# Will this change to a Trainium2 kernel pass its check?

The kernel runs 3 model parts in a row (pe, gru, lumina) on the 8 cores of one Trainium2 chip. It is written with Tile and Bass and kept as a source tree under src/, which a build step joins into one file. The check builds it, runs it in the instruction-level simulator with the race detector on, and compares the outputs with a reference. The source before the change passes.

## The change

~~~diff
--- a/src/lumina/mod.py
+++ b/src/lumina/mod.py
@@ -5,11 +5,10 @@
 def vector(k, which, c=0, count=1):
     at = KC * which + c
     return k.sb.l_mod[:, :, :].rearrange("p r j -> p (r j)")[:, at : at + count]
-def condition(k, batch, bank, free):
+def condition(k, batch, bank):
     nc, sb = k.nc, k.sb
     ps = sb.bank_bf(bank)[:, 0:KC]
     batch.done(k.pe)
-    k.pe.after(*free)
     k.act.after(k.pe, k.pe.mark(nc.tensor.transpose(ps, sb.v_cond[:, :], sb.k_ident[0:KC, 0:KC])))
     nc.scalar.copy(sb.l_c1[:, :], ps)
     k.pool.after(k.act, k.act.mark(nc.scalar.activation(out=sb.l_th[:, :], in_=ps, func=ACT.Tanh, scale=0.5)))
--- a/src/pe/attention.py
+++ b/src/pe/attention.py
@@ -5,8 +5,8 @@
 BANKS_NARROW, BANKS_WIDE, BANKS_FIRST = banks.of("max")[:1], banks.of("max")[1:2], banks.of("max_first")[::2]
 BANKS_SCORE, BANKS_OUT, BANKS_EARLY = banks.of("score"), banks.of("out"), banks.of("tile")[:2]
 JOBS = [(j, h) for j in range(len(CHUNKS)) for h in range(2)]
-WAIT, SPARE = 2, 11
-EARLY = 2
+WAIT, SPARE = -3, 11
+EARLY = 1
 LATER = (1, 3)
 class State:
     def __init__(self, k, p):
--- a/src/pe/first.py
+++ b/src/pe/first.py
@@ -52,7 +52,7 @@
         for part in project.product(self.k, self.p, n, which, line):
             part()
     def values(self, n, line):
-        project.turn_values(self.k, self.p, n, (self.k.pool, self.k.silu))
+        project.turn_values(self.k, self.p, n, (self.k.act, self.tables[2]))
         project.values(self.k, self.p, n, line)
     def spread(self, *which):
         sb, c = self.k.sb, CHUNKS[LOCAL]
@@ -77,7 +77,8 @@
         k.cols = vectors.turn(k, self.loads.late, project.BANK_SPARE)
     def condition(self):
         k = self.k
-        k.silu = mod.condition(k, self.loads.cond, project.BANK_SPARE, (k.act, max(self.tables.values())))
+        k.silu = mod.condition(k, self.loads.cond, project.BANK_SPARE)
+        self.angles.copied = k.act.n
         tables.use(k, tables.ATTENTION)
 def run(k, loads):
     f = First(k, loads)
@@ -97,64 +98,66 @@
     f.send(1, k.act)
     f.sums(2, 0, 1)
     f.root(2)
-    f.bias()
+    f.condition()
     f.scale(1)
     f.turn(1)
     f.keep(1)
     f.scale(2)
     f.turn(2)
     f.keep(2)
+    f.bias()
     f.gain()
     f.blank(2)
     f.spread()
     warm(k, project.BANK_SPARE, 3)
+    f.table()
+    f.spread(0)
     f.ready(0)
     f.product(0, K)
-    f.table()
-    f.spread(0)
     f.product(0, Q)
     f.angled(0, K)
+    f.table(0)
     f.product(0, V, k.dve)
     f.angled(0, Q)
-    f.table(0)
     f.spread(1)
+    f.blank(3, 4, 5, 6, 7)
     f.summed(0, K, k.act)
     f.summed(0, Q, k.dve)
     f.table(1)
-    f.condition()
-    f.blank(3, 4, 5, 6, 7)
     f.ready(1)
     f.product(1, K)
     f.product(1, Q)
     f.angled(1, K)
     f.summed(1, K, k.act)
     f.angled(1, Q)
+    f.product(1, V, k.dve)
     f.summed(1, Q, k.dve)
     f.blank(8, 9)
     consts.load_minus(k, loads.minus)
     vectors.load_late(k, loads.late)
-    s = attention.begin(k, f.p, f.n)
-    for part in project.product(k, f.p, 1, V, parts=4):
-        s.early(k, 1)
-        part()
     f.ready(2)
     f.product(2, K)
-    s.early(k, 1)
+    p = f.p
+    calls = lambda which, bank, free: project.product(k, p, 2, which, None, 4, bank, free)
+    part = calls(Q, project.BANKS_PRODUCT[V], lambda: p.raw[1, V])
+    s = attention.begin(k, p, f.n)
+    for i in range(2):
+        s.early(k, 1)
+        part[i]()
     f.angled(2, K)
+    part[2]()
+    part[3]()
     f.summed(2, K, k.act)
     loads.minus.done(k.pe)
-    s.early(k, 3)
+    s.early(k, 2)
     f.values(0, k.act)
     f.values(1, k.act)
-    p = f.p
     def queries():
         f.angled(2, Q)
         k.pe.after(*p.values[2])
         f.summed(2, Q, k.dve, project.BANK_SPARE)
-    calls = lambda which, bank, free: project.product(k, p, 2, which, None, 4, bank, free)
-    none = lambda: None
-    p.beside = (*calls(Q, project.BANKS_PRODUCT[V], lambda: p.raw[1, V]), none)
-    p.late = (*calls(V, project.BANK_SPARE, lambda: p.values[1]), lambda: f.values(2, k.act), queries)
+    p.beside = (*calls(V, project.BANK_SPARE, lambda: p.values[1]), lambda: None)
+    p.late = (lambda: f.values(2, k.act), lambda: None, queries)
     p.vectors = f.vectors
     return p, s
 
--- a/src/pe/layer.py
+++ b/src/pe/layer.py
@@ -17,12 +17,9 @@
     loads = Loads(k)
     k.x.open(k.pool, k.sb.x_open)
     consts.load(k, loads.consts)
-    load.x_and_weights(k, loads.x, loads.qkv)
     vectors.load_early(k, loads.early)
     tables.use(k, tables.GATES)
-    loads.qkv.done(k.sp)
-    load.angles(k, loads.angles)
-    load.condition(k, loads.cond)
+    load.x_and_weights(k, loads)
     return loads
 def run(k):
     nc, sb = k.nc, k.sb
--- a/src/pe/load.py
+++ b/src/pe/load.py
@@ -5,15 +5,15 @@
     x = k.ins["pe_x"][:, :]
     by_slot, by_block = x.rearrange("(i c b) d -> c b i d", c=CORES, b=16), x.rearrange("(i c b) d -> c i b d", c=CORES, b=16)
     return [by_slot[c, :, 0:8] for c in range(CORES)], [by_block[c, 8:10] for c in range(CORES)]
-def x_and_weights(k, tiles, weights):
-    block = lambda t: tiles[t].load(k.nc.sync, k.sb.pe_x[:, t - 1], k.ins["pe_x"][(7 + t) * P : (8 + t) * P, :])
-    weight = lambda i, name: weights.load(k.nc.sync, k.sb.w_qkv[:, i], k.ins[name][:, :].rearrange("(p k) n -> p k n", k=8))
-    tiles[0].load_own(k.nc.sync, k.sb.pe_xo[:, 0], own_rows(k)[0])
-    block(1)
-    block(2)
-    weight(1, "pe_w_k")
-    weight(0, "pe_w_q")
-    weight(2, "pe_w_v")
+def x_and_weights(k, loads):
+    loads.x[0].load_own(k.nc.sync, k.sb.pe_xo[:, 0], own_rows(k)[0])
+    loads.x[0].done(k.sp)
+    for t in (1, 2):
+        loads.x[t].load(k.nc.sync, k.sb.pe_x[:, t - 1], k.ins["pe_x"][(7 + t) * P : (8 + t) * P, :])
+    angles(k, loads.angles)
+    loads.cond.load(k.nc.sync, k.sb.v_cond[:, :], vectors.rows_of(k.ins["lumina_cond"]))
+    for i, name in ((1, "pe_w_k"), (0, "pe_w_q"), (2, "pe_w_v")):
+        loads.qkv.load(k.nc.sync, k.sb.w_qkv[:, i], k.ins[name][:, :].rearrange("(p k) n -> p k n", k=8))
 def last_rows(k, batch):
     batch.load_own(k.nc.sync, k.sb.pe_xo[0:32, 1], own_rows(k)[1])
 def angles(k, batch):
@@ -21,8 +21,6 @@
         src = k.ins[name][:, :]
         batch.load(k.nc.sync, k.sb.pe_angn2[:, i], src[1024:1280].rearrange("(t p) d -> p t d", p=P))
         batch.load(k.nc.sync, k.sb.pe_angn[:, i].rearrange("p t d -> p (t d)"), src[0:1024].rearrange("(p t) d -> p (t d)", t=8))
-def condition(k, batch):
-    batch.load(k.nc.sync, k.sb.v_cond[:, :], vectors.rows_of(k.ins["lumina_cond"]))
 def output_weights(k):
     src = k.ins["pe_w_o"][:, :].rearrange("(k p) n -> p k n", p=128)
     return [(f"w_o{i}", k.sb.w_o[:, 4 * i : 4 * i + 4], src[:, 4 * i : 4 * i + 4]) for i in range(2)]
~~~

## Review

The change touches src/pe/first.py most heavily, reordering the condition, table, bias and values steps. What is the definition of each helper in the unchanged file?

~~~text
$ cat -n src/pe/first.py | sed -n '1,80p'
1	from src.common import banks, consts, rope, tables, vectors
2	from src.common.warm import warm
3	from src.lumina import mod
4	from src.pe import attention, norm, project
5	from src.pe.config import CHUNKS, GATHERED, LOCAL, ORDER, by_block
6	from src.pe.project import K, Q, V
7	IDLE = (4, 1, 1)
8	BANKS_TILE = banks.of("tile")
9	def blank(k, i):
10	    sb, j, h = k.sb, i // 2 % 2, i % 2
11	    cols = slice(640 * j, 640 * j + 640)
12	    part, value = ((sb.pe_qa[64:128, h, cols], 0.0), (sb.pe_ka[64:128, h, cols], 1.0), (sb.pe_va[:, 5 * h : 5 * h + 5, 64:192], 1.0))[i // 4]
13	    k.pool.after(k.pool, k.pool.n)
14	    return k.pool.chain(k.nc.gpsimd.memset(part, value))
15	def gathered(table, cols):
16	    src, out = cols.rearrange("p (t i c h) -> p i c h t", t=8, i=8, c=8), []
17	    for i in GATHERED:
18	        first, blocks, at, n, _, _ = CHUNKS[i]
19	        dst = table[:, at : at + n].rearrange("p (c i h t) -> p i c h t", c=8, i=blocks, t=8)
20	        out.append((dst, src[:, first : first + blocks]))
21	    return out
22	class First:
23	    def __init__(self, k, loads):
24	        self.k, self.loads, self.n, self.p = k, loads, norm.Norm(), project.Chunks()
25	        self.angles, self.fold, self.make, self.tables = rope.Tables(k.sb.pe_angx, project.BANK_SPARE), project.Fold(), {}, {}
26	    def sums(self, t, *halves):
27	        norm.sums(self.k, self.n, t, self.loads.x[t], halves)
28	    def root(self, t):
29	        norm.root(self.k, self.n, t)
30	    def blank(self, *parts):
31	        for i in parts:
32	            self.p.blank = blank(self.k, i)
33	    def scale(self, t):
34	        norm.scale(self.k, self.n, t)
35	    def turn(self, t):
36	        norm.turn(self.k, self.n, t, BANKS_TILE[t], project.BANK_SPARE, IDLE[t])
37	    def send(self, i, line):
38	        norm.send(self.k, self.n, i, BANKS_TILE[norm.OWN], line)
39	    def keep(self, t):
40	        norm.keep(self.k, self.n, t, BANKS_TILE[t])
41	    def early(self):
42	        self.vector = vectors.turn_early(self.k, self.loads.early, project.BANKS_PRODUCT[V])
43	    def bias(self):
44	        project.fold_bias(self.k, self.fold, self.loads.qkv, self.vector)
45	    def gain(self):
46	        project.fold_gain(self.k, self.fold, self.vector)
47	    def ready(self, n):
48	        for pair in self.fold.scaled:
49	            self.k.pe.after(*pair)
50	        norm.ready(self.k, self.n, self.k.pe, ORDER[n])
51	    def product(self, n, which, line=None):
52	        for part in project.product(self.k, self.p, n, which, line):
53	            part()
54	    def values(self, n, line):
55	        project.turn_values(self.k, self.p, n, (self.k.pool, self.k.silu))
56	        project.values(self.k, self.p, n, line)
57	    def spread(self, *which):
58	        sb, c = self.k.sb, CHUNKS[LOCAL]
59	        tables = (sb.pe_cosT, sb.pe_sinT)
60	        self.loads.angles.done(self.k.pool)
61	        if which:
62	            jobs = [(sb.pe_angn[:, a], lambda cols, a=a: gathered(tables[a], cols)) for a in which]
63	        else:
64	            jobs = [(sb.pe_angn2[:, a], lambda cols, a=a: [(by_block(tables[a], c), cols.rearrange("p (i c b) -> p i c b", c=8, b=16))]) for a in range(2)]
65	        self.make[which] = self.angles.spread(self.k, jobs)
66	    def table(self, *which):
67	        mark = self.make[which]()
68	        for n in (1, 2) if which else (0,):
69	            self.tables[n] = mark
70	    def angled(self, n, which):
71	        project.angled(self.k, self.p, n, self.tables[n], which)
72	    def summed(self, n, which, line, bank=None):
73	        project.summed(self.k, self.p, n, which, line, bank)
74	    def vectors(self):
75	        k = self.k
76	        self.p.turns[2, Q].hold(k.pe)
77	        k.cols = vectors.turn(k, self.loads.late, project.BANK_SPARE)
78	    def condition(self):
79	        k = self.k
80	        k.silu = mod.condition(k, self.loads.cond, project.BANK_SPARE, (k.act, max(self.tables.values())))
~~~

Lines 1 to 80 showed the helpers; project.BANK_SPARE serves rope.Tables, norm turn, condition and the late vectors, so shared banks are a hazard. The change assigns to the copied attribute of rope.Tables. Hazards so far: the spare bank under condition and warm; semaphore counts; engine order; load order. What does Tables.spread wait on and write?

~~~text
$ cat -n src/common/rope.py | sed -n '1,60p'
1	from src.common.names import P
2	class Tables:
3	    def __init__(self, wide, bank):
4	        self.wide, self.bank, self.turned, self.copied = wide, bank, 0, 0
5	    def spread(self, k, jobs):
6	        nc, at = k.nc, 0
7	        k.pool.after(k.pe, self.turned)
8	        for angles, _ in jobs:
9	            n = angles.shape[1]
10	            src = angles.unsqueeze(3).broadcast_to([P, n, 32, 2])
11	            for half in range(2):
12	                spread = k.pool.mark(nc.gpsimd.tensor_copy(self.wide[:, at : at + n, half], src))
13	            at += n
14	        return lambda: self.turn(k, jobs, spread)
15	    def turn(self, k, jobs, spread):
16	        nc, sb, at = k.nc, k.sb, 0
17	        k.pe.after(k.pool, spread)
18	        k.pe.after(k.act, self.copied)
19	        ps, todo = sb.bank_bf(self.bank), []
20	        for angles, copies in jobs:
21	            n = angles.shape[1]
22	            for t in range(at, at + n):
23	                src = self.wide[:, t].rearrange("p h i two -> p (h i two)")
24	                inst = nc.tensor.transpose(ps[:, t * P : (t + 1) * P], src, sb.k_ident[:, :])
25	            todo += copies(ps[:, at * P : (at + n) * P])
26	            at += n
27	        self.turned = k.pe.mark(inst)
28	        k.act.after(k.pe, self.turned)
29	        for dst, src in todo:
30	            self.copied = k.act.mark(nc.scalar.copy(dst, src))
31	        return self.copied
32	class Turn:
33	    def __init__(self, raw, turned, read):
34	        self.raw, self.turned, self.read = raw, turned, read
35	    def hold(self, line):
36	        for pair in self.read:
37	            line.after(*pair)
38	def products(k, raw, raw_mark, cos, sin, t1, t2, free):
39	    k.dve.after(*raw_mark)
40	    k.dve.after(k.pe, free)
41	    k.nc.vector.tensor_mul(t1, raw, cos)
42	    return k.dve.mark(k.nc.vector.tensor_mul(t2, raw, sin))
43	def add(k, mark, bank, n, t1, t2, outs):
44	    nc, sb = k.nc, k.sb
45	    ps = sb.bank(bank)[:, 0:n]
46	    k.pe.after(k.dve, mark)
47	    nc.tensor.matmul(ps, lhsT=sb.k_ident[:, :], rhs=t1, start=True, stop=False)
48	    turned = k.pe.mark(nc.tensor.matmul(ps, lhsT=sb.k_turn[:, :], rhs=t2, start=False, stop=True))
49	    read = []
50	    for rows, dst, line in outs:
51	        line.after(k.pe, turned)
52	        read.append((line, line.mark((nc.scalar.copy if line is k.act else nc.vector.tensor_copy)(dst, ps[rows]))))
53	    return Turn(mark, turned, read)
~~~

Lines 17 and 18 make k.pe wait for the pool spread and for k.act at copied before transposing into the bank, and line 7 makes k.pool wait for turned. In src/lumina/mod.py, what does condition place on each engine after its transpose?

~~~text
$ cat -n src/lumina/mod.py | sed -n '1,50p'
1	from src.common import banks, vectors
2	from src.common.names import ACT, P
3	from src.lumina.config import GAIN_A, GAIN_M, KC, SHIFT_A
4	BANK = banks.of("mod")
5	def vector(k, which, c=0, count=1):
6	    at = KC * which + c
7	    return k.sb.l_mod[:, :, :].rearrange("p r j -> p (r j)")[:, at : at + count]
8	def condition(k, batch, bank, free):
9	    nc, sb = k.nc, k.sb
10	    ps = sb.bank_bf(bank)[:, 0:KC]
11	    batch.done(k.pe)
12	    k.pe.after(*free)
13	    k.act.after(k.pe, k.pe.mark(nc.tensor.transpose(ps, sb.v_cond[:, :], sb.k_ident[0:KC, 0:KC])))
14	    nc.scalar.copy(sb.l_c1[:, :], ps)
15	    k.pool.after(k.act, k.act.mark(nc.scalar.activation(out=sb.l_th[:, :], in_=ps, func=ACT.Tanh, scale=0.5)))
16	    k.pool.chain(nc.gpsimd.tensor_mul(sb.l_c0[:, :], sb.l_th[:, :], sb.l_c1[:, :]))
17	    k.pool.chain(nc.gpsimd.tensor_add(sb.l_c0[:, :], sb.l_c0[:, :], sb.l_c1[:, :]))
18	    return k.pool.chain(nc.gpsimd.tensor_scalar_mul(sb.l_silu[:, :], sb.l_c0[:, :], 0.5))
19	def chunk(k, j, silu):
20	    nc, sb = k.nc, k.sb
21	    k.pe.after(k.pool, silu)
22	    for i in range(3):
23	        k.stream.wait(k.pe, f"l_mod{i}")
24	    for c in range(KC):
25	        inst = nc.tensor.matmul(sb.bank(BANK)[:, j : j + 1], lhsT=sb.l_w_mod[:, c, j * P : (j + 1) * P], rhs=sb.l_silu[:, c : c + 1], start=(c == 0), stop=(c == KC - 1))
26	    return inst
27	def columns(k, silu, blocks):
28	    for j in blocks:
29	        inst = chunk(k, j, silu)
30	    return k.pe.mark(inst)
31	def keep(k, mark):
32	    k.dve.after(k.pe, mark)
33	    return k.dve.mark(k.nc.vector.tensor_add(k.sb.l_modown[:, :], k.sb.bank(BANK)[:, 0:9], vectors.col(k, "lumina_b_mod", 0, 9)))
34	def send(k, read, past):
35	    for line, m in (*past, (k.dve, read)):
36	        k.pool.after(line, m)
37	    k.x.gather("mod", k.sb.l_mod[:, :, :], k.sb.l_modown[:, :])
38	def gains(k):
39	    nc, sb = k.nc, k.sb
40	    k.x.arrived(k.dve, "mod")
41	    nc.vector.tensor_copy(sb.l_sh[:, :], vector(k, SHIFT_A, 0, KC))
42	    nc.vector.tensor_scalar_add(sb.l_g1[:, :], vector(k, GAIN_A, 0, KC), 1.0)
43	    return k.dve.mark(nc.vector.tensor_scalar_add(sb.l_g2[:, :], vector(k, GAIN_M, 0, KC), 1.0))
~~~

Lines 11 to 18 of mod.condition show that free was the wait of k.pe before the transpose into the spare bank, while batch.done remains. The move puts it after root(2). Which engines and banks do sums, root, scale, turn, send and keep use in src/pe/norm.py?

~~~text
$ cat -n src/pe/norm.py | sed -n '1,75p'
1	from src.common import consts
2	from src.common.names import ALU, CORES, P
3	from src.common.warm import warm
4	from src.pe.config import CHUNKS, EPS, GATHERED, KC, LOCAL
5	OWN, LAST = 0, (1, 2)
6	class Norm:
7	    def __init__(self):
8	        self.sums, self.stats, self.roots, self.rows, self.turned, self.copied = {}, {}, {}, {}, {}, {}
9	def rows_of(k, t):
10	    return k.sb.pe_x[:, t - 1] if t else k.sb.pe_xo[:, 0]
11	def sums(k, s, t, x_batch, halves):
12	    x_batch.done(k.dve)
13	    for half in halves:
14	        s.sums[t] = k.dve.mark(k.nc.vector.bn_stats(k.sb.v_st[:, t, half], rows_of(k, t)[:, 512 * half : 512 * half + 512]))
15	def root(k, s, t):
16	    nc, sb, rs = k.nc, k.sb, k.sb.v_rs[:, t : t + 1]
17	    k.dve.after(k.dve, s.sums[t])
18	    s.stats[t] = k.dve.mark(nc.vector.bn_aggr(sb.v_mv[:, t], sb.v_st[:, t].rearrange("p a b -> p (a b)")))
19	    k.pool.after(k.dve, s.stats[t])
20	    k.pool.chain(nc.gpsimd.tensor_scalar_add(rs, sb.v_mv[:, t, 1:2], EPS))
21	    s.roots[t] = k.pool.mark(consts.inverse_root(k, rs, 1))
22	def scale(k, s, t):
23	    nc, sb = k.nc, k.sb
24	    k.dve.after(k.pool, s.roots[t])
25	    k.dve.after(k.dve, s.stats[t])
26	    s.rows[t] = k.dve.mark(
27	        nc.vector.tensor_scalar(out=sb.pe_hn[:, t], in0=rows_of(k, t), scalar1=sb.v_mv[:, t, 0:1], scalar2=sb.v_rs[:, t : t + 1], op0=ALU.subtract, op1=ALU.mult)
28	    )
29	def turned_rows(k, bank):
30	    return k.sb.bank_bf(bank).rearrange("p (k t) -> p k t", k=KC)
31	def turn(k, s, t, bank, spare, idle):
32	    ps = turned_rows(k, bank)
33	    warm(k, spare, idle)
34	    k.pe.after(k.dve, s.rows[t])
35	    for c in range(KC):
36	        inst = k.nc.tensor.transpose(ps[:, c], k.sb.pe_hn[:, t, c:1024:KC], k.sb.k_ident[:, :])
37	    s.turned[t] = k.pe.mark(inst)
38	def send(k, s, i, bank, line):
39	    nc, sb = k.nc, k.sb
40	    line.after(k.pe, s.turned[OWN])
41	    if i:
42	        line.after(*s.copied[OWN, i - 1])
43	    copy = nc.scalar.copy if line is k.act else nc.vector.tensor_copy
44	    first, blocks = CHUNKS[i][:2]
45	    src = turned_rows(k, bank).rearrange("p k (b i) -> p k i b", i=8)[:, :, first : first + blocks]
46	    s.copied[OWN, i] = line, line.mark(copy(sb.pe_hs[:, i].rearrange("p k (i b) -> p k i b", b=16), src))
47	    k.pool.after(*s.copied[OWN, i])
48	    k.x.gather(f"h{i}", inputs(k, i).rearrange("p r k t -> p r (k t)"), sb.pe_hs[:, i].rearrange("p k t -> p (k t)"))
49	def keep(k, s, t, bank):
50	    _, blocks, _, _, _, _ = CHUNKS[LOCAL]
51	    dst = k.sb.pe_hT2[:, :, :].rearrange("p k (c i b) -> p k i c b", c=CORES, i=blocks)[:, :, t - LAST[0]]
52	    k.act.after(k.pe, s.turned[t])
53	    s.copied[t] = k.act, k.act.mark(k.nc.scalar.copy(dst, turned_rows(k, bank).rearrange("p k (c b) -> p k c b", b=16)))
54	def inputs(k, i):
55	    return (k.sb.pe_hT0, k.sb.pe_hT1)[i][:, :, :, :]
56	def columns(k, i, c):
57	    return inputs(k, i)[:, :, c] if i in GATHERED else k.sb.pe_hT2[:, c]
58	def ready(k, s, line, i):
59	    if i in GATHERED:
60	        k.x.arrived(line, f"h{i}")
61	    for t in () if i in GATHERED else LAST:
62	        line.after(*s.copied[t])
~~~

norm.turn at lines 31 to 36 runs warm on the spare bank ahead of its wait for s.rows, and after the move turn(1) follows condition while k.act may still read that bank. What does warm write?

~~~text
$ grep -rnE . src/common/warm.py
1:def warm(k, bank, count):
2:    rhs = k.sb.k_mats[:, :, :].rearrange("p a b -> p (a b)")
3:    for _ in range(count):
4:        k.nc.tensor.matmul(k.sb.bank(bank), lhsT=k.sb.k_ident[:, :], rhs=rhs, start=True, stop=True)
~~~

warm at src/common/warm.py:3 to 4 writes the full bank with no wait, so condition followed by turn(1) may overwrite what k.act reads. Whether after, mark and chain carry any hidden ordering is open: where are they defined in src/?

~~~text
$ grep -rnE 'def (after|mark|chain|bank|bank_bf|done|use|of|wait|load|load_own|ordered|start|pe|act)\(|^class ' src
src/main.py:11:class Kern:
src/pe/first.py:22:class First:
src/pe/norm.py:6:class Norm:
src/pe/output.py:6:class Own:
src/pe/layer.py:10:class Loads:
src/pe/layer.py:16:def start(k):
src/pe/mlp.py:59:class RowsOf:
src/pe/project.py:8:class Fold:
src/pe/project.py:33:class Chunks:
src/pe/attention.py:11:class State:
src/gru/output.py:4:class Output:
src/gru/layer.py:16:class Entry:
src/gru/layer.py:35:class Early:
src/gru/steps.py:8:class Steps:
src/common/arena.py:16:class Arena:
src/common/arena.py:31:    def bank(self, first, count=1):
src/common/arena.py:33:    def bank_bf(self, first, count=1):
src/common/banks.py:65:def of(name):
src/common/lines.py:2:class Line:
src/common/lines.py:8:    def mark(self, inst):
src/common/lines.py:12:    def chain(self, inst):
src/common/lines.py:16:    def after(self, line, value):
src/common/lines.py:20:class Batch:
src/common/lines.py:23:    def load(self, engine, out, in_):
src/common/lines.py:27:    def load_own(self, engine, out, by_rank):
src/common/lines.py:31:    def done(self, line):
src/common/stream.py:2:class Stream:
src/common/stream.py:25:    def wait(self, line, key):
src/common/tables.py:5:def use(k, name):
src/common/results.py:3:class Rows:
src/common/consts.py:22:def load(k, batch):
src/common/rope.py:2:class Tables:
src/common/rope.py:32:class Turn:
src/common/exchange.py:5:class Exchange:
src/common/softmax.py:2:class Pass:
src/build.py:43:class Module:
src/build.py:158:def load(name):
src/lumina/layer.py:8:class Angles:
src/lumina/fold.py:6:class Fold:
~~~

The grep lists Line at src/common/lines.py:2 and Batch at line 20. Does after place a wait at once on the engine, does mark increment one semaphore per line, and does Batch.done count all loads queued so far?

~~~text
$ cat -n src/common/lines.py | sed -n '1,45p'
1	from src.common.cores import arms
2	class Line:
3	    def __init__(self, tc, engine, name):
4	        self.e, self.name = engine, name
5	        self.sem = tc.alloc_semaphore(f"line_{name}")
6	        self.n = 0
7	        self.seen = {}
8	    def mark(self, inst):
9	        inst.then_inc(self.sem, 1)
10	        self.n += 1
11	        return self.n
12	    def chain(self, inst):
13	        value = self.mark(inst)
14	        self.after(self, value)
15	        return value
16	    def after(self, line, value):
17	        if value and self.seen.get(line.name, 0) < value:
18	            self.e.wait_ge(line.sem, value)
19	            self.seen[line.name] = value
20	class Batch:
21	    def __init__(self, tc, name):
22	        self.name, self.sem, self.n = name, tc.alloc_semaphore(f"batch_{name}"), 0
23	    def load(self, engine, out, in_):
24	        engine.dma_start(out=out, in_=in_).then_inc(self.sem, 16)
25	        self.n += 16
26	        return self
27	    def load_own(self, engine, out, by_rank):
28	        for _, rank in arms(engine):
29	            engine.dma_start(out=out, in_=by_rank[rank]).then_inc(self.sem, 16)
30	        self.n += 16
31	    def done(self, line):
32	        if line.seen.get(self.name, 0) < self.n:
33	            line.e.wait_ge(self.sem, self.n)
34	            line.seen[self.name] = self.n
~~~

Lines 8 to 19 show that mark only increments and after only emits wait_ge at the current place, so lines alone do not order warm after the k.act reads. A second open matter is where the spare bank lies. Which physical bank does banks.of return for spare, tile, pair, q, k, v, max, score and out?

~~~text
$ cat -n src/common/banks.py | sed -n '1,75p'
1	from src.common.stages import STAGES
2	ROWS = (
3	    ("tile", (0, 1, 4), "start", "qkv", ()),
4	    ("q", (2,), "start", "qkv", ()),
5	    ("k", (3,), "start", "qkv", ()),
6	    ("pair", (4, 5), "start", "qkv", ("tile",)),
7	    ("v", (6,), "start", "qkv", ()),
8	    ("spare", (7,), "start", "qkv", ()),
9	    ("max", (0, 1, 2), "att", "att", ()),
10	    ("max_first", (1, 2, 3, 4), "att", "att", ("max",)),
11	    ("score", (3, 4, 5), "att", "att", ("max_first",)),
12	    ("out", (6, 7), "att", "att", ()),
13	    ("own", (1, 2), "att", "att", ("max", "max_first")),
14	    ("mod", (0,), "att", "att", ("max",)),
15	    ("wo", (0, 1, 2, 3), "wo", "wo", ()),
16	    ("norm_b", (0, 1), "wo", "wo", ("wo",)),
17	    ("wo_b", (6,), "wo", "wo", ()),
18	    ("norm", (4, 5), "wo", "wo", ()),
19	    ("warm_wo", (3,), "wo", "wo", ("wo",)),
20	    ("up", (0, 1, 2, 3, 6, 7, 4, 5), "up", "up", ()),
21	    ("down", (0, 1, 2, 3), "down", "down", ()),
22	    ("rows0", (4, 7), "gru_out", "gru_out", ()),
23	    ("gate_rx", (0, 1), "gru", "gru", ()),
24	    ("gate_z", (2, 3), "gru", "gru", ()),
25	    ("gate_h", (4,), "gru", "gru", ()),
26	    ("state", (5, 6), "down", "gru", ()),
27	    ("warm_gru", (7,), "gru", "gru", ()),
28	    ("shift", (7, 3), "gru", "gru", ("gate_z", "warm_gru")),
29	    ("angles", (1,), "gru", "gru", ("gate_rx",)),
30	    ("late", (1, 3), "gru", "gru_out", ("gate_rx", "gate_z", "shift", "angles")),
31	    ("norm_x", (0, 2), "gru_out", "l_in", ()),
32	    ("rows1_late", (5,), "gru_out", "l_in", ()),
33	    ("down_last", (5,), "l_in", "l_in", ("rows1_late",)),
34	    ("warm_in", (3,), "l_in", "l_in", ()),
35	    ("pack", (0, 1, 2), "l_qkv", "l_qkv", ()),
36	    ("mean", (3, 4), "l_qkv", "l_qkv", ()),
37	    ("rows0_last", (5,), "l_qkv", "l_qkv", ()),
38	    ("l_v", (6, 7), "l_qkv", "l_qkv", ()),
39	    ("l_score", (0, 1, 2), "l_att", "l_att", ()),
40	    ("l_max", (3, 4, 5), "l_att", "l_att", ()),
41	    ("l_out", (3, 4, 5), "l_att", "l_att", ("l_max",)),
42	    ("l_row", (6, 7), "l_att", "l_att", ()),
43	    ("warm_att", (7,), "l_att", "l_att", ("l_row",)),
44	    ("early", (7,), "l_att", "l_att", ("l_row", "warm_att")),
45	    ("part", (0, 1, 2, 6), "l_wo", "l_wo", ()),
46	    ("sum", (7, 0), "l_wo", "l_wo", ("part",)),
47	    ("rows1_early", (2,), "l_wo", "l_wo", ("part",)),
48	    ("l_norm", (3, 4), "l_wo", "l_wo", ()),
49	    ("warm_wo2", (5,), "l_wo", "l_wo", ()),
50	    ("gate", (0, 2), "l_ff", "l_ff", ()),
51	    ("gated", (1, 6), "l_ff", "l_ff", ()),
52	    ("part2", (3, 4, 5, 7), "l_down", "l_down", ()),
53	    ("sum2", (0, 6), "l_down", "l_down", ()),
54	    ("rows2", (1, 2), "l_down", "l_down", ()),
55	)
56	def checked(rows):
57	    stage, table = STAGES.index, {}
58	    for i, (name, banks, first, last, _) in enumerate(rows):
59	        for other, others, a, b, _ in rows[:i]:
60	            meet = stage(first) <= stage(b) and stage(a) <= stage(last) and set(banks) & set(others)
61	            assert not meet or other in rows[i][4], (other, name)
62	        table[name] = banks
63	    return table
64	TABLE = checked(ROWS)
65	def of(name):
66	    banks = TABLE[name]
67	    return banks[0] if len(banks) == 1 else banks
~~~

banks.py line 8 puts spare in bank 7 alone during start to qkv. Besides the bank-7 warm hazard, where is tables.use called in src/, and where is a tile_critical section opened?

~~~text
$ grep -rnE 'tables\.use|def use|GATES|ATTENTION|k\.nc\.scalar\.load|seen|tile_critical|critical' src
src/pe/first.py:81:        tables.use(k, tables.ATTENTION)
src/pe/layer.py:22:    tables.use(k, tables.GATES)
src/pe/layer.py:60:    tables.use(k, tables.GELU)
src/pe/layer.py:63:    tables.use(k, tables.GATES)
src/gru/layer.py:33:    tables.use(k, tables.ATTENTION)
src/gru/steps.py:6:GATES = {"r": slice(0, 1), "z": slice(1, 2), "n": slice(2, 3), "r n": slice(0, 3, 2)}
src/gru/steps.py:12:    cols = GATES[gates]
src/schedule.py:59:        tables.use(k, tables.SILU)
src/common/sections.py:9:    with k.tc.tile_critical(name=name, done=done):
src/common/lines.py:7:        self.seen = {}
src/common/lines.py:17:        if value and self.seen.get(line.name, 0) < value:
src/common/lines.py:19:            self.seen[line.name] = value
src/common/lines.py:32:        if line.seen.get(self.name, 0) < self.n:
src/common/lines.py:34:            line.seen[self.name] = self.n
src/common/stream.py:32:        if line.seen.get(name, 0) < value:
src/common/stream.py:34:            line.seen[name] = value
src/common/tables.py:1:ATTENTION = "natural_log_exp_and_others"
src/common/tables.py:3:GATES = "sigmoid_and_others"
src/common/tables.py:5:def use(k, name):
src/common/exchange.py:39:        if line.seen.get(key, 0) < value:
src/common/exchange.py:41:            line.seen[key] = value
src/common/exchange.py:46:            if line.seen.get(name, 0) < count:
src/common/exchange.py:48:                line.seen[name] = count
src/build.py:175:    def needs(a, b, seen):  # whether loading a needs b loaded first
src/build.py:176:        seen.add(a)
src/build.py:177:        return any(x == b or (x not in seen and needs(x, b, seen)) for x in LOADED[a].strong - {a})
~~~

The grep located tile_critical at src/common/sections.py:9. A deadlock is also open: how does EARLY drive src/pe/attention.py?

~~~text
$ cat -n src/pe/attention.py | sed -n '1,80p'
1	from src.common import banks, softmax
2	from src.common.names import AXIS, P
3	from src.pe.config import CHUNKS, ORDER, SCALE, TILES
4	PIECES = ((0, 512), (512, 768))
5	BANKS_NARROW, BANKS_WIDE, BANKS_FIRST = banks.of("max")[:1], banks.of("max")[1:2], banks.of("max_first")[::2]
6	BANKS_SCORE, BANKS_OUT, BANKS_EARLY = banks.of("score"), banks.of("out"), banks.of("tile")[:2]
7	JOBS = [(j, h) for j in range(len(CHUNKS)) for h in range(2)]
8	WAIT, SPARE = 2, 11
9	EARLY = 2
10	LATER = (1, 3)
11	class State:
12	    def __init__(self, k, p):
13	        self.p = p
14	        self.narrow, self.wide, self.wide_first = (softmax.Pass(slots) for slots in (BANKS_NARROW, BANKS_WIDE, BANKS_FIRST))
15	        self.score_ring, self.early_ring = softmax.Pass(BANKS_SCORE), softmax.Pass(BANKS_EARLY)
16	        self.rows, self.scored, self.weighed, self.inverse, self.divided = {}, {}, {}, {}, {}
17	        self.first, self.maxes, row = [], [], None
18	        for i, job in enumerate(JOBS):
19	            first, second, finish = max_units(k, self, job, i < EARLY)
20	            self.first += first if i < EARLY else []
21	            units = second if i < EARLY else [unit for pair in zip(first, second) for unit in pair]
22	            at = 0 if i == 1 else 2
23	            self.maxes += [*units[:at], *([row] if row else []), *units[at:]]
24	            row = finish
25	        self.maxes += [lambda: None, row]
26	    def early(self, k, count):
27	        for _ in range(count):
28	            self.first.pop(0)()
29	def max_units(k, s, job, early):
30	    sb, nc = k.sb, k.nc
31	    j, h = job
32	    _, _, t0, n, _, _ = CHUNKS[j]
33	    tiles = n // P
34	    m, marks = sb.pe_m1[:, h, 0:tiles], []
35	    def unit(t, i):
36	        k0, width = PIECES[i]
37	        if (t, i) == (0, 0):
38	            s.p.turns[ORDER.index(j), 0].hold(k.pe)
39	        ring = ((s.early_ring if early else s.narrow), (s.wide if s.score_ring.count else s.wide_first))[i]
40	        softmax.max_unit(k, ring, sb.pe_qa[:, h, t0 + t * P : t0 + (t + 1) * P], sb.pe_ka[:, h], k0, width, sb.pe_m2[:, h, t, i : i + 1])
41	        if (t, i) == (tiles - 1, 1):
42	            k.dve.after(*ring.read[ring.count - 1])
43	            marks.append(k.dve.mark(nc.vector.reduce_max(out=m, in_=sb.pe_m2[:, h, 0:tiles], axis=AXIS.X)))
44	    def finish():
45	        s.rows[job] = k.act, softmax.max_rows(k, m, marks[0], tiles, s.narrow, sb.pe_qa[64:65, h, t0 : t0 + n], k.act)
46	    return [lambda t=t: unit(t, 0) for t in range(tiles)], [lambda t=t: unit(t, 1) for t in range(tiles)], finish
47	def units_of(job):
48	    tiles = 512 // CHUNKS[job[0]][3]
49	    return [(job, t, tiles) for t in range(0, TILES, tiles)]
50	def score(k, s, job, t, tiles):
51	    sb, (j, h) = k.sb, job
52	    _, _, t0, n, _, _ = CHUNKS[j]
53	    probs = (sb.pe_PT0, sb.pe_PT1)[h]
54	    if t == 0:
55	        k.pe.after(*s.rows[job])
56	    free = (k.pe, s.weighed.get((j - 1, h, t + tiles - 1)))
57	    keys = [sb.pe_ka[:, h, u * P : (u + 1) * P] for u in range(t, t + tiles)]
58	    s.scored[job, t] = softmax.score_unit(k, s.score_ring, sb.pe_qa[:, h, t0 : t0 + n], keys, n, SCALE, probs[:, t : t + tiles, 0:n], free)
59	def value(k, s, job, t, tiles):
60	    sb, (j, h) = k.sb, job
61	    n = CHUNKS[j][3]
62	    probs = (sb.pe_PT0, sb.pe_PT1)[h]
63	    if t == 0:
64	        k.pe.after(k.dve, s.divided.get((j - 1, h)))
65	    for u in range(t, t + tiles):
66	        s.weighed[j, h, u] = softmax.value_unit(k, sb.bank(BANKS_OUT[h])[:, 0:n], sb.pe_va[:, u, h * P : h * P + P], probs[:, u, 0:n], s.scored[job, t], u == 0, u == TILES - 1)
67	def invert(k, s, job):
68	    sb, (j, h) = k.sb, job
69	    n = CHUNKS[j][3]
70	    mine, sums = softmax.halves(h == 1)
71	    k.act.after(k.pe, s.weighed[j, h, TILES - 1])
72	    k.act.after(k.dve, s.divided.get((j - 1, h)))
73	    k.act.chain(softmax.log(k, sb.pe_ln[mine, 0:n], sb.bank(BANKS_OUT[h])[sums, 0:n]))
74	    s.inverse[job] = k.act.mark(softmax.inverse(k, sb.pe_rl[mine, 0:n], sb.pe_ln[mine, 0:n]))
75	def divide(k, s, job):
76	    sb, (j, h) = k.sb, job
77	    _, _, _, n, each, own = CHUNKS[j]
78	    mine = softmax.halves(h == 1)[0]
79	    src = sb.bank(BANKS_OUT[h])[mine, 0:n].rearrange("p (c w) -> p c w", w=each)
80	    rec = sb.pe_rl[mine, 0:n].rearrange("p (c w) -> p c w", w=each)
~~~

With EARLY at 1 the four pops match the CHUNKS tile count only if chunk 0 has 512 columns. A memory hazard remains: where do l_c0, l_c1, l_th, l_silu and v_cond lie and from which stage?

~~~text
$ grep -rnE '"(l_c0|l_c1|l_th|l_silu|v_cond|l_c[0-9]|v_st|pe_hn|pe_angx|v_rs|v_mv|pe_angn2?|pe_x|pe_xo|pe_vb)"|STAGES =|CHUNKS =|ORDER,? ?=|ORDER =|LOCAL' src
src/pe/first.py:5:from src.pe.config import CHUNKS, GATHERED, LOCAL, ORDER, by_block
src/pe/first.py:58:        sb, c = self.k.sb, CHUNKS[LOCAL]
src/pe/norm.py:4:from src.pe.config import CHUNKS, EPS, GATHERED, KC, LOCAL
src/pe/norm.py:50:    _, blocks, _, _, _, _ = CHUNKS[LOCAL]
src/pe/config.py:8:CHUNKS = ((0, 4, 0, 512, 64, 0), (4, 4, 512, 512, 64, 64), (8, 2, 1024, 256, 32, 128))
src/pe/config.py:9:GATHERED, LOCAL = (0, 1), 2
src/pe/config.py:10:ORDER = (LOCAL, *GATHERED)
src/pe/plan.py:12:    ("pe_xo", DN_TAIL_AT, (P, 2, 1024), BF, "start", "att"),
src/pe/plan.py:13:    ("pe_hn", DN_HEAD_AT, (P, 3, 1024), BF, "start", "qkv"),
src/pe/plan.py:14:    ("pe_x", DN_HEAD_AT + 6144, (P, 2, 1024), BF, "start", "qkv"),
src/pe/plan.py:16:    ("pe_angx", DN_HEAD_AT + 12288, (P, 8, 2, 32, 2), BF, "start", "qkv"),
src/pe/plan.py:17:    ("pe_vb", DN_HEAD_AT + 14336, (P, 2, 512), BF, "start", "qkv"),
src/pe/plan.py:32:    ("v_cond", A0 + 54272, (12, P), BF, "start", "qkv"),
src/pe/plan.py:33:    ("pe_angn", A0 + 52224, (P, 2, 8, 32), BF, "start", "qkv"),
src/pe/plan.py:34:    ("pe_angn2", A0 + 53248, (P, 2, 2, 32), BF, "start", "qkv"),
src/pe/load.py:5:    x = k.ins["pe_x"][:, :]
src/pe/load.py:9:    block = lambda t: tiles[t].load(k.nc.sync, k.sb.pe_x[:, t - 1], k.ins["pe_x"][(7 + t) * P : (8 + t) * P, :])
src/common/stages.py:1:STAGES = ("start", "qkv", "att", "wo", "up", "down", "gru", "gru_out", "l_in", "l_qkv", "l_att", "l_wo", "l_ff", "l_down", "end")
src/common/vectors.py:23:    ("v_st", 1600, (P, 3, 2, 6), F32, "start", "end"),
src/common/vectors.py:24:    ("v_mv", 1760, (P, 3, 2), F32, "start", "end"),
src/common/vectors.py:25:    ("v_rs", 3840, (P, 3), F32, "start", "end"),
src/lumina/plan.py:13:    ("l_silu", 3264, (P, 12), BF, "start", "wo"),
src/lumina/plan.py:18:    ("l_th", 3776, (P, 12), F32, "start", "gru"),
src/lumina/plan.py:19:    ("l_c0", 3872, (P, 12), F32, "start", "gru"),
src/lumina/plan.py:20:    ("l_c1", 1280, (P, 12), F32, "start", "gru"),
src/lumina/plan.py:64:    ("l_c2", V0 + 28160, (P, 12, 32), F32, "l_down", "l_down"),
src/lumina/plan.py:68:AFTER_TRUNK = ("l_recv", "l_h2all", "l_PT", "l_lnr", "l_rl", "l_m2", "l_send", "l_x2", "l_x2b", "l_c", "l_sq2", "l_rstd", "l_h2", "l_hid", "l_sg", "l_c2", "l_y", "l_yn", "g_yT")
src/lumina/plan.py:74:    "k_mats", "l_mod", "l_recv", "l_x2", "l_h2all", "l_w_gate", "l_w_up", "l_w_down", "l_sg", "l_hid", "l_send", "l_c2", "l_y", "l_yn",
~~~

l_c0, l_c1, l_th and l_silu begin at start and v_cond holds to qkv, so those placements do not bar the move; l_c1 shows 12 columns. Last open deadlock matter: which waits do softmax.max_unit and max_rows place with the pass rings, now that job 1's narrow units run on the narrow ring after the early ring?

~~~text
$ grep -rnE . src/common/softmax.py
1:from src.common.names import ACT, AXIS, P
2:class Pass:
3:    def __init__(self, banks):
4:        self.banks, self.count, self.written, self.read = banks, 0, {}, {}
5:    def take(self, k):
6:        u = self.count
7:        self.count += 1
8:        if u >= len(self.banks):
9:            k.pe.after(*self.read[u - len(self.banks)])
10:        return u, self.banks[u % len(self.banks)]
11:def max_unit(k, ring, q, keys, k0, n, out):
12:    nc = k.nc
13:    u, bank = ring.take(k)
14:    ps = k.sb.bank(bank, -(-n // 512))
15:    for at in range(0, n, 512):
16:        m = min(512, n - at)
17:        inst = nc.tensor.matmul(ps[:, at : at + m], lhsT=q, rhs=keys[:, k0 + at : k0 + at + m], start=True, stop=True)
18:    ring.written[u] = k.pe.mark(inst)
19:    k.dve.after(k.pe, ring.written[u])
20:    ring.read[u] = (k.dve, k.dve.mark(nc.vector.reduce_max(out=out, in_=ps[:, 0:n], axis=AXIS.X)))
21:def max_rows(k, m, mark, count, ring, q_row, copier):
22:    nc = k.nc
23:    u, bank = ring.take(k)
24:    ps = k.sb.bank(bank)[64:65, 0 : count * P]
25:    k.pe.after(k.dve, mark)
26:    for i in range(count):
27:        inst = nc.tensor.matmul(ps[:, i * P : (i + 1) * P], lhsT=m[:, i : i + 1], rhs=k.sb.k_minus[:, :], start=True, stop=True)
28:    ring.written[u] = k.pe.mark(inst)
29:    copier.after(k.pe, ring.written[u])
30:    copy = nc.scalar.copy if copier is k.act else nc.vector.tensor_copy
31:    ring.read[u] = (copier, copier.mark(copy(q_row, ps)))
32:    return ring.read[u][1]
33:def score_unit(k, ring, q, keys, n, scale, probs, probs_free):
34:    nc = k.nc
35:    u, bank = ring.take(k)
36:    ps = k.sb.bank(bank)[:, 0 : len(keys) * n].rearrange("p (t n) -> p t n", n=n)
37:    for t, tile in enumerate(keys):
38:        inst = nc.tensor.matmul(ps[:, t], lhsT=tile, rhs=q, start=True, stop=True)
39:    ring.written[u] = k.pe.mark(inst)
40:    k.act.after(k.pe, ring.written[u])
(52 lines in all)
~~~

softmax.py:8-9 makes k.pe wait for a slot's former read within the same Pass; the first use of a slot carries no ring wait, so the rings alone do not order the early ring against the others on banks 0 and 1. What does the check report for bank 7, where warm follows condition with no wait on k.act?

## Verdict

1. The change moves condition from after table(1) to between root(2) and scale(1), and drops its free wait.
2. condition (src/lumina/mod.py:13-15) transposes on k.pe into bank 7 (src/common/banks.py:8). k.act then reads the first 12 columns twice, in copy and Tanh.
3. Before, turns (1) and (2) and the warm run after spread stood ahead of condition; values later handed turn_values the wait for k.silu, which follows the Tanh. Now angles.copied guards the transposes of Tables.turn alone (src/common/rope.py:18).
4. scale(1) places nothing on k.pe. turn(1) starts with one warm (norm.py:33, IDLE[1] = 1), ahead of its first k.pe.after. warm.py:4 writes the full bank 7 and carries no wait, so k.pe may overwrite the bank while k.act reads it.
5. lines.py:16-19 adds waits where asked alone, and the body is a critical section (sections.py:9).
6. Closed: the condition tensors start at stage start (lumina/plan.py:13-20, pe/plan.py:32). EARLY = 1 gives four early units, popped 2 + 2. A reused slot waits for its former read in the same Pass (softmax.py:8-9). The angle wait is tables[2], the mark of table(1).
7. Less weighed: the load order on k.sp, where x[0] was queued before its wait. No cycle was seen. The unordered write and read of bank 7 decide it.

Forecast: data race.

## The check

~~~text
tile_stack_pe_gru_lumina.py: 48 modules, 2307 lines
E   concourse.bass_interp.WorkerRaceCondition: Worker process crashed during simulation: 1 (exit code 1), 2 (exit code 1), 3 (exit code 1), 4 (exit code 1), 5 (exit code 1), 6 (exit code 1), 7 (exit code 1), 8 (exit code 1)
E   Worker 1 raised bass_rust.PsumBankConflict: PSUM bank conflict (core 0): Activation READ(psum_banks) and the earlier PE WRITE(psum_banks) both use PSUM bank 7, partitions 0-31, and nothing orders them: the earlier instruction is PE instruction #33 and engine Activation is only synchronized with PE instructions through #32. Two engines may not access one 2048-byte PSUM bank within the same 32-partition quadrant at the same time, reads included and whether or not their bytes overlap (here partitions 0-127 on PE and 0-127 on Activation): the bank is one single-ported RAM per partition and the hardware does not arbitrate. On trn2 the NEFF runs to completion and NRT reports TRAINIUM_NC_ERROR_TYPE_PSUM_COLLISION (NRT_EXEC_COMPLETED_WITH_ERR, code 1004), a colliding read can return corrupted data and a colliding Activation or DVE write is mostly dropped; measured for every pairing of a PE write, an Activation read or write and a DVE read or write in one block, clean across quadrants and across banks. Order the two with a semaphore wait, or put them on different banks. (neuron-cc's sched
E   Prior Instruction I-623 :  PE Matmult out=[dt.float32@psum_banks_set+3584:[[4096, 128], [1, 512]]] in=[dt.bfloat16@timed_kernel/k_mats_94_set:[[512, 128], [1, 512]], dt.bfloat16@timed_kernel/k_mats_94_set:[[512, 128], [1, 128]]] start_tensor_calc=True stop_tensor_calc=True tile_size=(128, 128) tile_position=(0, 0)  layer=timed_kernel
E   Current Instruction I-611 : ACT TensorCopy wait:S[line_pe]>=3 out=[dt.float32@timed_kernel/l_c1_190_set:[[12, 128], [1, 12]]] in=[dt.bfloat16@psum_banks_set+7168:[[8192, 128], [1, 12]]]  layer=timed_kernel
E   Prior WRITE AP: PhysicalAccessPattern(ap=[[4096, 128], [1, 512]], offset=3584, dtype=dt.float32, dynamic_ap_info=None, memref='psum_banks', memsetref='psum_banks_set', shape_register=None, bass_ap=None)
E   Current READ AP: PhysicalAccessPattern(ap=[[8192, 128], [1, 12]], offset=7168, dtype=dt.bfloat16, dynamic_ap_info=None, memref='psum_banks', memsetref='psum_banks_set', shape_register=None, bass_ap=None)
E   Prior Instruction Traceback:
E     File "test_sim_stack_pe_gru_lumina.py", line 1161, in test_tile_stack_pe_gru_lumina
E       _rtest()
E     File "test_sim_stack_pe_gru_lumina.py", line 867, in test_tile_stack_pe_gru_lumina
E       _ret = tile_stack_pe_gru_lumina_kernel(tc, ins, outs)
E     File "src/main.py:35, in tile_stack_pe_gru_lumina_kernel
E       schedule__run(k)
E     File "src/schedule.py:15, in schedule__run
E       schedule__stages(k)
E     File "src/schedule.py:21, in schedule__stages
E       y, last_product, entry, angles = pe_layer__run(k)
E     File "src/pe/layer.py:28, in pe_layer__run
E       projected, s = pe_first__run(k, loads)
E     File "src/pe/first.py:103, in pe_first__run
E       f.turn(1)
E     File "src/pe/first.py:36, in turn
E       pe_norm__turn(self.k, self.n, t, pe_first__BANKS_TILE[t], pe_project__BANK_SPARE, pe_first__IDLE[t])
E     File "src/pe/norm.py:33, in pe_norm__turn
E       common_warm__warm(k, spare, idle)
E     File "src/common/warm.py:4, in common_warm__warm
E       k.nc.tensor.matmul(k.sb.bank(bank), lhsT=k.sb.k_ident[:, :], rhs=rhs, start=True, stop=True)
E   Current Instruction Traceback:
E     File "test_sim_stack_pe_gru_lumina.py", line 1161, in test_tile_stack_pe_gru_lumina
E       _rtest()
E     File "test_sim_stack_pe_gru_lumina.py", line 867, in test_tile_stack_pe_gru_lumina
E       _ret = tile_stack_pe_gru_lumina_kernel(tc, ins, outs)
E     File "src/main.py:35, in tile_stack_pe_gru_lumina_kernel
E       schedule__run(k)
E     File "src/schedule.py:15, in schedule__run
E       schedule__stages(k)
E     File "src/schedule.py:21, in schedule__stages
E       y, last_product, entry, angles = pe_layer__run(k)
E     File "src/pe/layer.py:28, in pe_layer__run
E       projected, s = pe_first__run(k, loads)
...
E       k.silu = lumina_mod__condition(k, self.loads.cond, pe_project__BANK_SPARE)
E     File "src/lumina/mod.py:13, in lumina_mod__condition
E       nc.scalar.copy(sb.l_c1[:, :], ps)
E   (The other workers' errors are in this exception's `raised`, and on stderr.)
1 failed
~~~

## Finding the cause

Worker 1 raised PsumBankConflict, PE instruction #33 being warm from turn(1) and Activation the copy at mod.py:13. Do the other workers in check.log name a different pair or bank?

~~~text
$ grep -rnE 'PsumBankConflict|RaceCondition|Prior Instruction I-|Current Instruction I-' check.log
558:E   concourse.bass_interp.WorkerRaceCondition: Worker process crashed during simulation: 1 (exit code 1), 2 (exit code 1), 3 (exit code 1), 4 (exit code 1), 5 (exit code 1), 6 (exit code 1), 7 (exit code 1), 8 (exit code 1)
559:E   Worker 1 raised bass_rust.PsumBankConflict: PSUM bank conflict (core 0): Activation READ(psum_banks) and the earlier PE WRITE(psum_banks) both use PSUM bank 7, partitions 0-31, and nothing orders them: the earlier instruction is PE instruction #33 and engine Activation is only synchronized with PE instructions 
561:E   Prior Instruction I-623 :  PE Matmult out=[dt.float32@psum_banks_set+3584:[[4096, 128], [1, 512]]] in=[dt.bfloat16@timed_kernel/k_mats_94_set:[[512, 128], [1, 512]], dt.bfloat16@timed_kernel/k_mats_94_set:[[512, 128], [1, 128]]] start_tensor_calc=True stop_tensor_calc=True tile_size=(128, 128) tile_position=(0,
562:E   Current Instruction I-611 : ACT TensorCopy wait:S[line_pe]>=3 out=[dt.float32@timed_kernel/l_c1_190_set:[[12, 128], [1, 12]]] in=[dt.bfloat16@psum_banks_set+7168:[[8192, 128], [1, 12]]]  layer=timed_kernel
~~~

The grep finds the message of worker 1 alone (core 0, PE instruction #33, bank 7); the errors of the other workers are not among these lines. One missing order would explain the printed pair. Does a wait of k.pe for the Tanh mark, placed at the end of First.condition, let the kernel pass?

The message names PE instruction #33, the warm matmul of turn(1) (src/pe/first.py:103, norm.py:33, warm.py:4), against the Activation copy at src/lumina/mod.py:13, both on PSUM bank 7. The change moved f.condition() ahead of f.scale(1) and f.turn(1). condition transposes into bank 7 on k.pe, and k.act reads it twice, in the copy and in the Tanh. scale(1) places no wait on k.pe, and turn(1) begins with a warm that carries none, so the warm writes 512 columns of the bank while the reads may be pending. The line angles.copied = k.act.n is used in src/common/rope.py:18 alone, ahead of the table transposes, which is later than turn(1).

~~~diff
--- a/src/pe/first.py
+++ b/src/pe/first.py
@@ -79,6 +79,7 @@
         k = self.k
         k.silu = mod.condition(k, self.loads.cond, project.BANK_SPARE)
         self.angles.copied = k.act.n
+        k.pe.after(k.act, self.angles.copied)
         tables.use(k, tables.ATTENTION)
 def run(k, loads):
     f = First(k, loads)
~~~

The kernel likely passes: k.pe waits for the Tanh mark before any later warm, and k.act needs nothing from k.pe after the condition transpose to reach that mark, so no cycle arises. The early position of condition is kept.

~~~text
tile_stack_pe_gru_lumina.py: 48 modules, 2308 lines
Relative error of output 0 in the simulator: 2.944e-03
Relative error of output 1 in the simulator: 4.073e-03
Relative error of output 2 in the simulator: 4.555e-03
1 passed
~~~

## Why

The change moved f.condition() in src/pe/first.py ahead of f.turn(1). condition transposes into PSUM bank 7 on k.pe, and k.act reads the result in a copy and a Tanh. scale(1) puts nothing on k.pe, and turn(1) starts with a warm, a matmul over 512 columns of bank 7, before its first wait. Worker 1 raised PsumBankConflict between that matmul, PE instruction #33, and the Activation copy at src/lumina/mod.py:13. With one wait of k.pe on the Tanh mark added in First.condition, the check passed. That wait also precedes the later warms of first.run, so the runs do not isolate whether those would conflict too.

To carry away: condition's reads of bank 7 failed where a warm of first.run followed them unwaited, and held where those warms came earlier or k.pe first waited for the Tanh mark.

Read before the verdict: src/pe/first.py:1-80, src/common/rope.py:1-60, src/lumina/mod.py:1-50, src/pe/norm.py:1-75, src/common/lines.py:1-45, src/common/banks.py:1-75, src/pe/attention.py:1-80.
